# Will this change to a Trainium2 kernel pass its check?

The kernel runs 3 model parts in a row (internlm, longf, tinymoe) on the 8 cores of one Trainium2 chip. It is written with Tile and Bass and kept as a source tree under src/, which a build step joins into one file. The check builds it, runs it in the instruction-level simulator with the race detector on, and compares the outputs with a reference. The source before the change passes.

## The change

~~~diff
--- a/src/common/arena.py
+++ b/src/common/arena.py
@@ -10,12 +10,12 @@
 assert C + 3 * PIECE <= 229344
 SLOTS = [zone + n * PIECE for zone in (A, B, C) for n in range(3)]
 BANKS = {
-    0: "x transposed (chunks 0..7); internlm output, blocks 0..2; scores of longf unit 12; longf output and down; expert sum",
-    1: "x transposed (chunks 8..15); q/k transposed of tiles 3, 4; weights of unit 9; scores of longf unit 13; internlm output, blocks 3..7; longf down; expert sum",
+    0: "x transposed (chunks 0..7); scores of unit 8; internlm output, blocks 0..2; scores of longf unit 12; longf output and down; expert sum",
+    1: "x transposed (chunks 8..15); q/k transposed of tiles 3, 4; scores of unit 8; weights of unit 9; scores of longf unit 13; internlm output, blocks 3..7; longf down; expert sum",
     2: "q/k/v, even tiles; scores of unit 9; longf k of tile 1; weights of odd longf units; longf up; y0 turned back; expert sum",
     3: "q/k/v, odd tiles; scores of unit 9; longf q/v of tile 1; mix of odd longf units; longf up; y0 of tile 0 turned back; gate, even",
     4: "q/k transposed of tiles 0..2, weights of a unit transposed; x1 transposed; norms; up, even",
-    5: "scores, even units (unit 8 takes 5 and 6); longf k of tile 0; longf up; gate, odd",
+    5: "scores, even units; longf k of tile 0; longf up; gate, odd",
     6: "scores, odd units; longf q/v of tile 0; longf down; up, odd",
     7: "mix of a unit; gates of the expert layer; longf down; rows of the expert layer (5 and 6 too)",
 }
--- a/src/internlm/attend.py
+++ b/src/internlm/attend.py
@@ -4,7 +4,7 @@
     i, g = u // GROUP, u % GROUP
     if i < TILES - 1:
         return i, g, 128 * (i + 1), k.bank[5 + g], k.bank16[4]
-    two = k.every[:, 5:7] if g == 0 else k.every[:, 2:4]
+    two = k.every[:, 0:2] if g == 0 else k.every[:, 2:4]
     return i, g, 640, two.rearrange("p b n -> p (b n)"), k.bank16[1 if g else 4]
 def scores_pe(k, u):
     i, g, n, s, _ = where(k, u)
@@ -13,7 +13,7 @@
     if u < 8:
         free = [(k.s.ex, u - 1)] if u >= 2 else []
     else:
-        free = [(k.s.ex, 8)] if g == 0 else [(k.s.ve, TILES)]
+        free = [] if g == 0 else [(k.s.ve, TILES)]
     q, keys = k.t.qkT[:, g, 128 * i : 128 * i + 128], k.t.qkT[:, 2]
     softmax.scores_pe(k, u, s, [(q, keys[:, lo : min(lo + 512, n)], lo) for lo in range(0, n, 512)], [(k.t.causal, n - 128)], free)
 def max_dve(k, u):
@@ -23,7 +23,7 @@
 def weigh_dve(k, u):
     softmax.weigh_dve(k, u, where(k, u)[2])
 def turn_pe(k, u):
-    free = [(k.s.ke, TILES)] if u == 9 else [(k.s.te, u), (k.s.ke, min(u // GROUP + 1, 3))]
+    free = [(k.s.ex, 9)] if u == 9 else [(k.s.te, u), (k.s.ke, min(u // GROUP + 1, 3))]
     softmax.turn_pe(k, u, where(k, u)[2], where(k, u)[4], free)
 def turned_act(k, u):
     softmax.turned(k, u, where(k, u)[2], where(k, u)[4], k.nc.scalar)
--- a/src/internlm/output.py
+++ b/src/internlm/output.py
@@ -1,6 +1,6 @@
 from src.common.routes import CORES, EIGHT
 from src.common.stream import BIG, PARTS, RING
-from src.internlm.config import BIG_O, CHUNKS, FIRST, GROUP, LOAD_XO, OWN, STEPS, TILES, UNITS, block
+from src.internlm.config import BIG_O, CHUNKS, FIRST, GROUP, LOAD_XO, OWN, STEPS, UNITS, block
 def blocks(k, n):
     lo, hi, bank = STEPS[n]
     return k.bank[bank][:, 0 : OWN * (hi - lo)].rearrange("p (b t) -> p b t", t=OWN)
@@ -11,7 +11,7 @@
             pe.wait_ge(k.ring[j % RING], 16 * (j // RING + 1))
         for j in BIG_O:
             pe.wait_ge(k.big[j % BIG], 16 * PARTS * (j // BIG + 1))
-        pe.wait_ge(s.xe, 2 * TILES)
+        pe.wait_ge(s.ex, UNITS - 1)
     elif n == 1:
         pe.wait_ge(s.ex, UNITS + 6)
     else:
--- a/src/order/attention.py
+++ b/src/order/attention.py
@@ -46,14 +46,14 @@
     attend.scores_pe(k, 9)
     attend.mix_pe(k, 6)
     attend.turn_pe(k, 7)
-    warm.pe(k, 2, 0)
+    warm.pe(k, 2, 6)
     attend.mix_pe(k, 7)
-    warm.pe(k, 3, 0)
+    warm.pe(k, 2, 6)
     attend.turn_pe(k, 8)
     attend.turn_pe(k, 9)
-    warm.pe(k, 3, 0)
+    warm.pe(k, 2, 6)
     attend.mix_pe(k, 8)
-    warm.pe(k, 3, 0)
+    warm.pe(k, 2, 6)
     attend.mix_pe(k, 9)
     output.begin_pe(k, 0)
     for b in range(3):
@@ -82,8 +82,8 @@
     project.value_act(k, 4)
     attend.exp_act(k, 7)
     attend.turned_act(k, 6)
+    attend.exp_act(k, 8)
     attend.turned_act(k, 7)
-    attend.exp_act(k, 8)
     attend.exp_act(k, 9)
     attend.turned_act(k, 8)
     attend.turned_act(k, 9)
@@ -101,24 +101,24 @@
             attend.mixed_dve(k, u - 1)
         attend.max_dve(k, u)
         attend.max_dve(k, u + 1)
+        attend.weigh_dve(k, u)
         if i < 4:
             turn.dve(k, i + 1, 0)
-        attend.weigh_dve(k, u)
+        attend.weigh_dve(k, u + 1)
         if i < 4:
             turn.dve(k, i + 1, 1)
-        attend.weigh_dve(k, u + 1)
         attend.mixed_dve(k, u)
     project.products_dve(k, 4)
     attend.max_dve(k, 6)
     attend.max_dve(k, 7)
     attend.mixed_dve(k, 5)
     attend.weigh_dve(k, 6)
+    attend.max_dve(k, 8)
     attend.weigh_dve(k, 7)
+    attend.max_dve(k, 9)
     attend.mixed_dve(k, 6)
-    attend.max_dve(k, 8)
-    attend.max_dve(k, 9)
+    attend.weigh_dve(k, 8)
     attend.mixed_dve(k, 7)
-    attend.weigh_dve(k, 8)
     attend.weigh_dve(k, 9)
     attend.mixed_dve(k, 8)
     attend.mixed_dve(k, 9)
~~~

## Review

The diff reorders ACT and DVE in attention.py, changes the warm calls of PE, and moves the scores of unit 8 from banks 5 and 6 to banks 0 and 1, dropping their wait on ex 8. What is the order of calls on PE in src/order/attention.py, around the hunks of the diff?

~~~text
$ cat -n src/order/attention.py | sed -n '1,80p'
1	from src.common import consts, warm
2	from src.internlm import attend, gather, heads, norm, output, plan, project, turn
3	from src.longf import handover
4	from src.longf import plan as lplan
5	from src.tinymoe import plan as mplan
6	def sp(k):
7	    plan.load(k)
8	    lplan.load_heads(k)
9	    plan.load_output(k)
10	    lplan.load_output(k)
11	    lplan.load_small(k)
12	    mplan.load_small(k)
13	    mplan.load_pieces(k, 0, 1)
14	    k.here = k.nc.sync.partition_id() == 0
15	def pe(k):
16	    for i in range(2):
17	        turn.pe(k, i)
18	        project.pe(k, i, 0, 16, ("wk", "wv"))
19	    project.pe(k, 0, 0, 16, ("wq",))
20	    turn.pe(k, 2)
21	    project.pe(k, 1, 0, 16, ("wq",))
22	    for i in range(2, 5):
23	        u = 2 * (i - 2)
24	        project.pe(k, i, 0, 3)
25	        if u:
26	            attend.mix_pe(k, u - 1)
27	        heads.pe(k, i - 2)
28	        project.pe(k, i, 3, 8)
29	        attend.scores_pe(k, u)
30	        attend.scores_pe(k, u + 1)
31	        if i < 4:
32	            turn.pe(k, i + 1)
33	        project.pe(k, i, 8, 12)
34	        if i == 4:
35	            heads.pe(k, 3)
36	        attend.turn_pe(k, u)
37	        project.pe(k, i, 12, 16)
38	        attend.mix_pe(k, u)
39	        attend.turn_pe(k, u + 1)
40	    attend.scores_pe(k, 6)
41	    attend.scores_pe(k, 7)
42	    attend.mix_pe(k, 5)
43	    heads.pe(k, 4)
44	    attend.turn_pe(k, 6)
45	    attend.scores_pe(k, 8)
46	    attend.scores_pe(k, 9)
47	    attend.mix_pe(k, 6)
48	    attend.turn_pe(k, 7)
49	    warm.pe(k, 2, 0)
50	    attend.mix_pe(k, 7)
51	    warm.pe(k, 3, 0)
52	    attend.turn_pe(k, 8)
53	    attend.turn_pe(k, 9)
54	    warm.pe(k, 3, 0)
55	    attend.mix_pe(k, 8)
56	    warm.pe(k, 3, 0)
57	    attend.mix_pe(k, 9)
58	    output.begin_pe(k, 0)
59	    for b in range(3):
60	        output.block_pe(k, 0, b)
61	def act(k):
62	    lplan.load_biases(k)
63	    k.nc.scalar.preload_act_table_set("natural_log_exp_and_others")
64	    norm.act(k, 0)
65	    norm.act(k, 1)
66	    norm.act(k, 2)
67	    project.value_act(k, 0)
68	    for i in range(2, 5):
69	        u = 2 * (i - 2)
70	        heads.act(k, i - 2)
71	        project.value_act(k, i - 1)
72	        if i < 4:
73	            norm.act(k, i + 1)
74	        attend.exp_act(k, u)
75	        attend.exp_act(k, u + 1)
76	        if i == 4:
77	            heads.act(k, 3)
78	        attend.turned_act(k, u)
79	        attend.turned_act(k, u + 1)
80	    attend.exp_act(k, 6)
~~~

Lines 15 to 60 give the PE order: heads.pe(4) at 43 precedes scores 8 and 9 at 45 and 46, and turn_pe 8 and 9 sit at 52 and 53. What order do ACT and DVE follow from line 80 to the end, where the diff moves exp_act(8), max_dve and weigh_dve?

~~~text
$ cat -n src/order/attention.py | sed -n '80,150p'
80	    attend.exp_act(k, 6)
81	    heads.act(k, 4)
82	    project.value_act(k, 4)
83	    attend.exp_act(k, 7)
84	    attend.turned_act(k, 6)
85	    attend.turned_act(k, 7)
86	    attend.exp_act(k, 8)
87	    attend.exp_act(k, 9)
88	    attend.turned_act(k, 8)
89	    attend.turned_act(k, 9)
90	def dve(k):
91	    for i in range(2):
92	        for b in range(2):
93	            turn.dve(k, i, b)
94	    project.products_dve(k, 0)
95	    turn.dve(k, 2, 0)
96	    turn.dve(k, 2, 1)
97	    for i in range(2, 5):
98	        u = 2 * (i - 2)
99	        project.products_dve(k, i - 1)
100	        if u:
101	            attend.mixed_dve(k, u - 1)
102	        attend.max_dve(k, u)
103	        attend.max_dve(k, u + 1)
104	        if i < 4:
105	            turn.dve(k, i + 1, 0)
106	        attend.weigh_dve(k, u)
107	        if i < 4:
108	            turn.dve(k, i + 1, 1)
109	        attend.weigh_dve(k, u + 1)
110	        attend.mixed_dve(k, u)
111	    project.products_dve(k, 4)
112	    attend.max_dve(k, 6)
113	    attend.max_dve(k, 7)
114	    attend.mixed_dve(k, 5)
115	    attend.weigh_dve(k, 6)
116	    attend.weigh_dve(k, 7)
117	    attend.mixed_dve(k, 6)
118	    attend.max_dve(k, 8)
119	    attend.max_dve(k, 9)
120	    attend.mixed_dve(k, 7)
121	    attend.weigh_dve(k, 8)
122	    attend.weigh_dve(k, 9)
123	    attend.mixed_dve(k, 8)
124	    attend.mixed_dve(k, 9)
125	    output.dve(k, 0)
126	def pool(k):
127	    consts.pool(k)
128	    project.sums(k, 0, k.nc.gpsimd)
129	    project.sums(k, 1, k.nc.gpsimd)
130	    gather.pool(k, 0)
131	    project.sums(k, 2, k.nc.gpsimd)
132	    gather.pool(k, 1)
133	    project.sums(k, 3, k.nc.gpsimd)
134	    project.sums(k, 4, k.nc.gpsimd)
135	    gather.pool(k, 2)
136	    gather.pool(k, 3)
137	    gather.pool(k, 4)
138	    handover.pool(k)
139	    gather.sent_pool(k)
140	PROGRAMS = (consts.act, sp, pool, pe, act, dve)
~~~

Lines 80 to 125 give the ACT and DVE order; the new ACT order puts exp_act(8) ahead of turned_act(7). The bodies of these calls are in src/internlm/attend.py, which the diff edits in where, scores_pe and turn_pe. Which semaphores and tiles does each use there, and which go on to softmax?

~~~text
$ cat -n src/internlm/attend.py | sed -n '1,60p'
1	from src.common import softmax
2	from src.internlm.config import GROUP, TILES
3	def where(k, u):
4	    i, g = u // GROUP, u % GROUP
5	    if i < TILES - 1:
6	        return i, g, 128 * (i + 1), k.bank[5 + g], k.bank16[4]
7	    two = k.every[:, 5:7] if g == 0 else k.every[:, 2:4]
8	    return i, g, 640, two.rearrange("p b n -> p (b n)"), k.bank16[1 if g else 4]
9	def scores_pe(k, u):
10	    i, g, n, s, _ = where(k, u)
11	    if g == 0:
12	        k.nc.tensor.wait_ge(k.s.ke, i + 1)
13	    if u < 8:
14	        free = [(k.s.ex, u - 1)] if u >= 2 else []
15	    else:
16	        free = [(k.s.ex, 8)] if g == 0 else [(k.s.ve, TILES)]
17	    q, keys = k.t.qkT[:, g, 128 * i : 128 * i + 128], k.t.qkT[:, 2]
18	    softmax.scores_pe(k, u, s, [(q, keys[:, lo : min(lo + 512, n)], lo) for lo in range(0, n, 512)], [(k.t.causal, n - 128)], free)
19	def max_dve(k, u):
20	    softmax.max_dve(k, u, where(k, u)[3], where(k, u)[2])
21	def exp_act(k, u):
22	    softmax.exp_act(k, u, where(k, u)[3], where(k, u)[2])
23	def weigh_dve(k, u):
24	    softmax.weigh_dve(k, u, where(k, u)[2])
25	def turn_pe(k, u):
26	    free = [(k.s.ke, TILES)] if u == 9 else [(k.s.te, u), (k.s.ke, min(u // GROUP + 1, 3))]
27	    softmax.turn_pe(k, u, where(k, u)[2], where(k, u)[4], free)
28	def turned_act(k, u):
29	    softmax.turned(k, u, where(k, u)[2], where(k, u)[4], k.nc.scalar)
30	def mix_pe(k, u):
31	    i = u // GROUP
32	    softmax.mix_pe(k, u, k.bank[7][:, 0:128], [k.t.v[:, j] for j in range(i + 1)], [(k.s.ve, i + 1), (k.s.me, u)])
33	def mixed_dve(k, u):
34	    i, g = u // GROUP, u % GROUP
35	    softmax.mixed(k, u, k.bank[7][:, 0:128], k.t.mine[:, i, 128 * g : 128 * g + 128], k.nc.vector)
~~~

In the diff attend.py hands its work to softmax.scores_pe, softmax.weigh_dve, softmax.turn_pe and softmax.turned. Which waits and increments does src/common/softmax.py give them, and do they number the units so that moving exp_act(8), max_dve and weigh_dve could break a count?

~~~text
$ cat -n src/common/softmax.py | sed -n '1,75p'
1	from src.common.types import ACT, ALU, X
2	def scores_pe(k, u, s, parts, masks, free):
3	    pe = k.nc.tensor
4	    for sem, value in free:
5	        pe.wait_ge(sem, value)
6	    todo = [(a, b, lo, True) for a, b, lo in parts] + [(k.t.ident, m, lo, False) for m, lo in masks]
7	    for n, (a, b, lo, new) in enumerate(todo):
8	        last = pe.matmul(s[:, lo : lo + b.shape[-1]], a, b, start=new, stop=n == len(todo) - 1, skip_group_check=True)
9	    last.then_inc(k.s.sc, 1)
10	def max_dve(k, u, s, n):
11	    k.nc.vector.wait_ge(k.s.sc, u + 1)
12	    k.nc.vector.tensor_reduce(k.t.stat[:, u, 0:1], s[:, 0:n], X, ALU.max, negate=True).then_inc(k.s.mx, 1)
13	def exp_act(k, u, s, n):
14	    act = k.nc.scalar
15	    if u >= 2:
16	        act.wait_ge(k.s.nm, u - 1)
17	    act.wait_ge(k.s.mx, u + 1)
18	    act.activation(k.t.p[:, u % 2, 0:n], s[:, 0:n], ACT.Exp, bias=k.t.stat[:, u, 0:1], accum_out=k.t.stat[:, u, 1:2]).then_inc(k.s.ex, 1)
19	def weigh_dve(k, u, n):
20	    dve = k.nc.vector
21	    dve.wait_ge(k.s.ex, u + 1)
22	    dve.reciprocal(k.t.stat[:, u, 2:3], k.t.stat[:, u, 1:2]).then_inc(k.s.rc, 1)
23	    if u >= 2:
24	        dve.wait_ge(k.s.pt, u - 1)
25	    dve.wait_ge(k.s.rc, u + 1)
26	    dve.tensor_scalar(k.t.pn[:, u % 2, 0:n], k.t.p[:, u % 2, 0:n], k.t.stat[:, u, 2:3], None, ALU.mult).then_inc(k.s.nm, 1)
27	def turn_pe(k, u, n, bank, free):
28	    pe = k.nc.tensor
29	    for sem, value in free:
30	        pe.wait_ge(sem, value)
31	    pe.wait_ge(k.s.nm, u + 1)
32	    for lo in range(0, n, 128):
33	        last = pe.transpose(bank[:, lo : lo + 128], k.t.pn[:, u % 2, lo : lo + 128], k.t.ident)
34	    last.then_inc(k.s.pt, 1)
35	def turned(k, u, n, bank, engine):
36	    if u >= 2:
37	        engine.wait_ge(k.s.pv, u - 1)
38	    engine.wait_ge(k.s.pt, u + 1)
39	    copy = engine.tensor_copy if engine is k.nc.vector else engine.copy
40	    copy(k.t.pT[:, u % 2, 0:n], bank[:, 0:n]).then_inc(k.s.te, 1)
41	def mix_pe(k, u, mix, values, free):
42	    pe = k.nc.tensor
43	    for sem, value in free:
44	        pe.wait_ge(sem, value)
45	    pe.wait_ge(k.s.te, u + 1)
46	    for j, v in enumerate(values):
47	        last = pe.matmul(mix, v, k.t.pT[:, u % 2, 128 * j : 128 * j + 128], start=j == 0, stop=j == len(values) - 1)
48	    last.then_inc(k.s.pv, 1)
49	def mixed(k, u, mix, dst, engine):
50	    engine.wait_ge(k.s.pv, u + 1)
51	    copy = engine.tensor_copy if engine is k.nc.vector else engine.copy
52	    copy(dst, mix).then_inc(k.s.me, 1)
~~~

softmax.py lines 13 to 31 order exp, weigh and transpose by counts, and where now gives unit 8 every[:, 0:2]. The arena text of the diff names q/k transposed of tiles 3 and 4 in bank 1, and attention.py line 43 is heads.pe(4). Which engine reads those, and when does ke rise?

~~~text
$ cat -n src/internlm/heads.py | sed -n '1,40p'
1	from src.common.types import ACT
2	from src.internlm.config import SCALE, TILES
3	def turned(k, i):
4	    return k.bank16[4 if i < 3 else 1][:, 0:384].rearrange("e (h t) -> e h t", h=3)
5	def pe(k, i):
6	    pe, t = k.nc.tensor, k.t
7	    if i in (1, 2):
8	        pe.wait_ge(k.s.te, 2 * i)
9	    if i == 3:
10	        pe.wait_ge(k.s.xe, 2 * TILES)
11	    if i >= 1:
12	        pe.wait_ge(k.s.ke, i)
13	    pe.wait_ge(k.s.ra, i + 1)
14	    for h in range(3):
15	        last = pe.transpose(turned(k, i)[:, h], t.qk[:, i % 2, h], t.ident)
16	    last.then_inc(k.s.kt, 1)
17	def act(k, i):
18	    a, t = k.nc.scalar, k.t
19	    a.wait_ge(k.s.kt, i + 1)
20	    rows = turned(k, i)
21	    a.activation(t.qkT[:, 0:2, 128 * i : 128 * i + 128], rows[:, 0:2], ACT.Copy, scale=SCALE)
22	    a.copy(t.qkT[:, 2, 128 * i : 128 * i + 128], rows[:, 2]).then_inc(k.s.ke, 1)
~~~

The diff moves turn.dve behind weigh_dve, drops the xe wait of output, and the arena text puts x transposed in banks 0 and 1. What do turn.pe and turn.dve in src/internlm/turn.py wait for, which bank does each use, and where does xe rise?

~~~text
$ cat -n src/internlm/turn.py | sed -n '1,40p'
1	from src.common.stream import RING
2	from src.common.types import ALU
3	from src.internlm.config import CHUNKS, LOAD_GAIN, LOAD_X
4	def pe(k, i):
5	    pe, t, j = k.nc.tensor, k.t, LOAD_X[i]
6	    if i == 0:
7	        pe.wait_ge(k.s.idl, 16)
8	    pe.wait_ge(k.ring[j % RING], 16 * (j // RING + 1))
9	    chunks = t.x[:, i].rearrange("t (p c) -> t c p", c=CHUNKS)
10	    for b in range(2):
11	        if i >= 1:
12	            pe.wait_ge(k.s.xe, 2 * (i - 1) + b + 1)
13	        for c in range(8):
14	            last = pe.transpose(k.bank16[b][:, 128 * c : 128 * c + 128], chunks[:, 8 * b + c], t.ident)
15	        last.then_inc(k.s.tx, 1)
16	def dve(k, i, b):
17	    dve, t = k.nc.vector, k.t
18	    if i == 0 and b == 0:
19	        dve.wait_ge(k.ring[LOAD_GAIN % RING], 16 * (LOAD_GAIN // RING + 1))
20	    if i >= 2:
21	        dve.wait_ge(k.s.acc, i - 1)
22	    dve.wait_ge(k.s.tx, 2 * i + b + 1)
23	    gain = t.gain[:, 8 * b : 8 * b + 8].unsqueeze(2).to_broadcast([128, 8, 128])
24	    dve.tensor_tensor(t.hT[:, i % 2, 8 * b : 8 * b + 8], k.bank16[b].rearrange("p (c t) -> p c t", c=8), gain, ALU.mult).then_inc(k.s.xe, 1)
~~~

heads.py line 4 puts q/k of tiles 3 and 4 in bank 1, ACT copies it at 21 and 22 and ke rises at 22; turn.py line 24 lets xe rise on DVE after reading banks 0 and 1. Which further lines of src name a PSUM bank, or call or define warm.pe with its bank argument?

~~~text
$ grep -rnE 'k\.bank|k\.every|bank16|\bevery\b|warm\.pe|BANKS' src
src/tinymoe/gates.py:18:    pe.matmul(k.bank[7][:, 0 : EXPERTS * TOKENS], t.ones[0:TOKENS, :], t.diag.rearrange("t e u -> t (e u)"), start=True, stop=True).then_inc(s.gq, 1)
src/tinymoe/gates.py:22:    dve.tensor_copy(t.gb.rearrange("p e t -> p (e t)"), k.bank[7][:, 0 : EXPERTS * TOKENS]).then_inc(s.gp, 1)
src/tinymoe/down.py:9:        y = k.bank[b][0:TOKENS]
src/tinymoe/experts.py:6:    return k.bank[BANK[kind][e % 2]][:, 0 : BLOCKS * TOKENS]
src/tinymoe/reduce.py:10:    k.nc.vector.tensor_copy(k.t.part[:, 512 * b : 512 * b + 512], k.bank[b][0:TOKENS]).then_inc(k.s.pd, 1)
src/tinymoe/reduce.py:14:    k.nc.scalar.copy(k.t.part[:, 512 * b : 512 * b + 512], k.bank[b][0:TOKENS]).then_inc(k.s.pa, 1)
src/tinymoe/enter.py:13:    k.nc.tensor.matmul(k.bank[4][:, 388:389], k.t.pair, k.t.ln[:, 4:5], start=True, stop=True).then_inc(k.s.rq, 1)
src/tinymoe/enter.py:17:    a.activation(t.ln[:, 5:6], k.bank[4][:, 388:389], ACT.Ln, scale=1.0 / HALF, bias=t.eps6).then_inc(rq, 1)
src/tinymoe/enter.py:30:            out = k.bank[7][32 * h : 32 * h + 32, ROWS * c : ROWS * c + ROWS]
src/tinymoe/enter.py:35:    k.nc.vector.tensor_copy(k.t.hown.rearrange("p c t -> p (c t)"), k.bank[7][0:64, 0 : ROWS * CHUNKS]).then_inc(k.s.hw, 1)
src/tinymoe/enter.py:55:        pe.matmul(k.bank[5 + r][:, 0 : ROWS * CHUNKS], t.rep[0:64, :], t.hx[:, r], start=True, stop=True).then_inc(s.hr, 1)
src/tinymoe/enter.py:61:        rows = k.bank[5 + r][:, 0 : ROWS * CHUNKS].rearrange("p (c t) -> p c t", c=CHUNKS)
src/main.py:27:            done[begun, 1] = [k.every, *(k.t.tensors[n] for n in sorted(k.t.used - set(outputs)))]
src/main.py:34:    k.bank, k.bank16, k.every = arena.banks(nc)
src/internlm/turn.py:14:            last = pe.transpose(k.bank16[b][:, 128 * c : 128 * c + 128], chunks[:, 8 * b + c], t.ident)
src/internlm/turn.py:24:    dve.tensor_tensor(t.hT[:, i % 2, 8 * b : 8 * b + 8], k.bank16[b].rearrange("p (c t) -> p c t", c=8), gain, ALU.mult).then_inc(k.s.xe, 1)
src/internlm/output.py:6:    return k.bank[bank][:, 0 : OWN * (hi - lo)].rearrange("p (b t) -> p b t", t=OWN)
src/internlm/project.py:7:    pe, t, acc = k.nc.tensor, k.t, k.bank[2 + i % 2]
src/internlm/project.py:31:    heads = k.bank[2 + i % 2][:, 0:384].rearrange("t (h e) -> t h e", h=3)
src/internlm/project.py:49:    a.activation(t.v[:, i], k.bank[2 + i % 2][:, 384:512], ACT.Copy, scale=t.rms[:, i : i + 1]).then_inc(k.s.ve, 1)
src/internlm/attend.py:6:        return i, g, 128 * (i + 1), k.bank[5 + g], k.bank16[4]
src/internlm/attend.py:7:    two = k.every[:, 5:7] if g == 0 else k.every[:, 2:4]
src/internlm/attend.py:8:    return i, g, 640, two.rearrange("p b n -> p (b n)"), k.bank16[1 if g else 4]
src/internlm/attend.py:32:    softmax.mix_pe(k, u, k.bank[7][:, 0:128], [k.t.v[:, j] for j in range(i + 1)], [(k.s.ve, i + 1), (k.s.me, u)])
src/internlm/attend.py:35:    softmax.mixed(k, u, k.bank[7][:, 0:128], k.t.mine[:, i, 128 * g : 128 * g + 128], k.nc.vector)
src/internlm/deliver.py:10:            last = pe.transpose(k.bank16[bank][0:n, 128 * b : 128 * b + 128], src[:, b], t.ident)
src/internlm/deliver.py:17:        src = k.bank16[bank][0:rows]
src/internlm/heads.py:4:    return k.bank16[4 if i < 3 else 1][:, 0:384].rearrange("e (h t) -> e h t", h=3)
src/common/warm.py:4:        k.nc.tensor.matmul(k.bank[bank], k.t.ident, rows, start=True, stop=True)
src/common/arena.py:12:BANKS = {
src/common/arena.py:31:    every = nc.alloc_psum_tensor("banks", [128, 8, 512], F32)
src/common/arena.py:32:    return [every[:, b] for b in range(8)], [every[:, b].bitcast(BF) for b in range(8)], every[:]
src/common/layernorm.py:11:    return k.bank[4][:, 384:386]
src/order/longf.py:5:    warm.pe(k, 20, 6)
src/order/longf.py:49:    warm.pe(k, 20, 6)
src/order/longf.py:99:    warm.pe(k, 20, 6)
src/order/mlp.py:19:    warm.pe(k, 3, 6)
src/order/mlp.py:24:    warm.pe(k, 6, 6)
src/order/mlp.py:31:    warm.pe(k, 16, 5)
src/order/mlp.py:33:    warm.pe(k, 8, 5)
(61 lines in all)
~~~

The diff drops waits on ex, ke and xe and adds waits of ex at 9; heads.py line 22 and turn.py line 24 raise ke and xe. Where in the whole of src are ex, xe, ke, ve and ra named, and can another increment meet the new waits?

~~~text
$ grep -rnE '\bs\.(ex|xe|ke|ve|ra|acc)\b' src
src/tinymoe/plan.py:23:        return [(s.tx, 2 * TILES), (s.sq, 3 * TILES), (s.acc, TILES)]
src/internlm/turn.py:12:            pe.wait_ge(k.s.xe, 2 * (i - 1) + b + 1)
src/internlm/turn.py:21:        dve.wait_ge(k.s.acc, i - 1)
src/internlm/turn.py:24:    dve.tensor_tensor(t.hT[:, i % 2, 8 * b : 8 * b + 8], k.bank16[b].rearrange("p (c t) -> p c t", c=8), gain, ALU.mult).then_inc(k.s.xe, 1)
src/internlm/output.py:14:        pe.wait_ge(s.xe, 2 * TILES)
src/internlm/output.py:16:        pe.wait_ge(s.ex, UNITS + 6)
src/internlm/project.py:10:        pe.wait_ge(k.s.ve, i - 1)
src/internlm/project.py:13:            pe.wait_ge(k.s.xe, 2 * i + c // 8 + 1)
src/internlm/project.py:21:        last.then_inc(k.s.acc, 1)
src/internlm/project.py:28:        dve.wait_ge(k.s.ra, i - 1)
src/internlm/project.py:30:    dve.wait_ge(k.s.acc, i + 1)
src/internlm/project.py:44:    engine.tensor_tensor(qk[:, :, 64:128], rot[:, 2], rot[:, 3], ALU.add).then_inc(k.s.ra, 1)
src/internlm/project.py:49:    a.activation(t.v[:, i], k.bank[2 + i % 2][:, 384:512], ACT.Copy, scale=t.rms[:, i : i + 1]).then_inc(k.s.ve, 1)
src/internlm/attend.py:12:        k.nc.tensor.wait_ge(k.s.ke, i + 1)
src/internlm/attend.py:14:        free = [(k.s.ex, u - 1)] if u >= 2 else []
src/internlm/attend.py:16:        free = [(k.s.ex, 8)] if g == 0 else [(k.s.ve, TILES)]
src/internlm/attend.py:26:    free = [(k.s.ke, TILES)] if u == 9 else [(k.s.te, u), (k.s.ke, min(u // GROUP + 1, 3))]
src/internlm/attend.py:32:    softmax.mix_pe(k, u, k.bank[7][:, 0:128], [k.t.v[:, j] for j in range(i + 1)], [(k.s.ve, i + 1), (k.s.me, u)])
src/internlm/heads.py:10:        pe.wait_ge(k.s.xe, 2 * TILES)
src/internlm/heads.py:12:        pe.wait_ge(k.s.ke, i)
src/internlm/heads.py:13:    pe.wait_ge(k.s.ra, i + 1)
src/internlm/heads.py:22:    a.copy(t.qkT[:, 2, 128 * i : 128 * i + 128], rows[:, 2]).then_inc(k.s.ke, 1)
src/common/softmax.py:18:    act.activation(k.t.p[:, u % 2, 0:n], s[:, 0:n], ACT.Exp, bias=k.t.stat[:, u, 0:1], accum_out=k.t.stat[:, u, 1:2]).then_inc(k.s.ex, 1)
src/common/softmax.py:21:    dve.wait_ge(k.s.ex, u + 1)
src/longf/output.py:10:    pe.wait_ge(s.ex, FIRST_UNIT + UNITS)
src/longf/project.py:18:        pe.wait_ge(s.ex, 10)
src/longf/attend.py:15:        free = {2: [(k.s.ys, 2)], 3: [(k.s.te, FIRST_UNIT)], 4: [(k.s.ex, u - 3)], 5: [(k.s.ex, u - 3)]}.get(u - FIRST_UNIT, [])
~~~

The greps show that ex rises at softmax.py 18, xe at turn.py 24, ke at heads.py 22, and that warm.py line 4 fills a bank. How does src/internlm/project.py, named by them at lines 7 to 49, hold banks 2 and 3 against scores of unit 9, and does products_dve end before them?

~~~text
$ cat -n src/internlm/project.py | sed -n '1,55p'
1	from src.common.stream import RING
2	from src.common.types import ACT, ALU
3	from src.internlm.config import CHUNKS, LOAD_SIN, LOAD_W
4	COLUMNS = {"wk": (256, 384), "wv": (384, 512), "wq": (0, 256)}
5	ALL = ("wk", "wv", "wq")
6	def pe(k, i, lo, hi, parts=ALL):
7	    pe, t, acc = k.nc.tensor, k.t, k.bank[2 + i % 2]
8	    if lo == 0 and i >= 2:
9	        pe.wait_ge(k.s.rp, i - 1)
10	        pe.wait_ge(k.s.ve, i - 1)
11	    for c in range(lo, hi):
12	        if c % 8 == 0:
13	            pe.wait_ge(k.s.xe, 2 * i + c // 8 + 1)
14	            for w in parts if i == 0 else ():
15	                j = LOAD_W[w][c // 8]
16	                pe.wait_ge(k.ring[j % RING], 16 * (j // RING + 1))
17	        for w in parts:
18	            a, b = COLUMNS[w]
19	            last = pe.matmul(acc[:, a:b], t.hT[:, i % 2, c], getattr(t, w)[:, c], start=c == 0 and w == "wk", stop=c == CHUNKS - 1, skip_group_check=True)
20	    if hi == CHUNKS and "wq" in parts:
21	        last.then_inc(k.s.acc, 1)
22	def products_dve(k, i):
23	    dve, t = k.nc.vector, k.t
24	    if i == 0:
25	        for j in (LOAD_SIN - 1, LOAD_SIN):
26	            dve.wait_ge(k.ring[j % RING], 16 * (j // RING + 1))
27	    if i >= 2:
28	        dve.wait_ge(k.s.ra, i - 1)
29	    dve.wait_ge(k.s.sq, 3 * i + 3)
30	    dve.wait_ge(k.s.acc, i + 1)
31	    heads = k.bank[2 + i % 2][:, 0:384].rearrange("t (h e) -> t h e", h=3)
32	    lo, hi = heads[:, :, 0:64], heads[:, :, 64:128]
33	    cos, sin = (t.cs[:, n, i].unsqueeze(1).to_broadcast([128, 3, 64]) for n in range(2))
34	    for n, (part, turn) in enumerate(((lo, cos), (hi, sin), (hi, cos), (lo, sin))):
35	        last = dve.scalar_tensor_tensor(t.rot[:, i % 2, n], part, t.rms[:, i : i + 1], turn, ALU.mult, ALU.mult)
36	    last.then_inc(k.s.rp, 1)
37	def sums(k, i, engine):
38	    t = k.t
39	    if i >= 2:
40	        engine.wait_ge(k.s.kt, i - 1)
41	    engine.wait_ge(k.s.rp, i + 1)
42	    rot, qk = t.rot[:, i % 2], t.qk[:, i % 2]
43	    engine.tensor_tensor(qk[:, :, 0:64], rot[:, 0], rot[:, 1], ALU.subtract)
44	    engine.tensor_tensor(qk[:, :, 64:128], rot[:, 2], rot[:, 3], ALU.add).then_inc(k.s.ra, 1)
45	def value_act(k, i):
46	    a, t = k.nc.scalar, k.t
47	    a.wait_ge(k.s.sq, 3 * i + 3)
48	    a.wait_ge(k.s.rp, i + 1)
49	    a.activation(t.v[:, i], k.bank[2 + i % 2][:, 384:512], ACT.Copy, scale=t.rms[:, i : i + 1]).then_inc(k.s.ve, 1)
~~~

attention.py line 73 puts norm.act(i + 1) before exp_act(u), and weigh_dve now stands ahead of turn.dve on DVE. Does src/internlm/norm.py make ACT wait for anything that turn.dve delivers, which would close a ring?

~~~text
$ cat -n src/internlm/norm.py | sed -n '1,40p'
1	from src.common.consts import EPS
2	from src.common.stream import RING
3	from src.common.types import ACT
4	from src.internlm.config import LOAD_X, WIDTH
5	def act(k, i):
6	    a, t, sq, j = k.nc.scalar, k.t, k.s.sq, LOAD_X[i]
7	    if i == 0:
8	        a.wait_ge(k.s.con, EPS)
9	    a.wait_ge(k.ring[j % RING], 16 * (j // RING + 1))
10	    a.activation(t.junk, t.x[:, i], ACT.Square, accum_out=t.ssq[:, i : i + 1]).then_inc(sq, 1)
11	    a.wait_ge(sq, 3 * i + 1)
12	    a.activation(t.lnv[:, i : i + 1], t.ssq[:, i : i + 1], ACT.Ln, scale=1.0 / WIDTH, bias=t.eps6).then_inc(sq, 1)
13	    a.wait_ge(sq, 3 * i + 2)
14	    a.activation(t.rms[:, i : i + 1], t.lnv[:, i : i + 1], ACT.Exp, scale=-0.5).then_inc(sq, 1)
~~~

The diff has output.begin_pe wait for ex at UNITS - 1 instead of xe, and its blocks take the bank from STEPS, imported from src/internlm/config.py. What are UNITS, TILES, GROUP and STEPS there, and so which unit does that wait cover and which bank do blocks 0 to 2 fill?

~~~text
$ cat -n src/internlm/config.py | sed -n '1,45p'
1	TOKENS, WIDTH, HEAD = 640, 2048, 128
2	TILES = 5
3	CHUNKS = 16
4	GROUP = 2
5	SCALE = 0.088388348
6	UNITS = TILES * GROUP
7	FIRST = 32
8	OWN = FIRST + 128
9	RANGES = ((0, 384), (768, 640))
10	BLOCKS = 8
11	STEPS = ((0, 3, 0), (3, 6, 1), (6, 8, 1))
12	LOAD_X = (0, 6, 9, 12, 13)
13	LOAD_GAIN = 1
14	LOAD_W = {"wk": (2, 4), "wv": (3, 5), "wq": (7, 8)}
15	LOAD_SIN = 11
16	LOAD_XO = 17
17	LOADS = 18
18	BIG_O = (0, 1, 2, 3)
19	def block(ap, b):
20	    return ap[:, 0:384].rearrange("p (q b) -> p b q", b=3)[:, b] if b < 3 else ap[:, 128 * b : 128 * b + 128]
21	def tile_of(rank):
22	    return 1 + rank // 2
23	def columns_of(rank):
24	    (a, n), (b, m) = RANGES
25	    return [(a + n * (rank % 2), 0, n), (b + m * (rank % 2), n, m)]
~~~

config.py lines 2 to 11 give UNITS 10, so the new wait is ex at 9, and blocks 0 to 2 lie in bank 0. norm.py waits for no turn.dve. Does src/internlm/output.py still use the dropped name TILES, and how do its blocks start in bank 0?

~~~text
$ cat -n src/internlm/output.py | sed -n '1,60p'
1	from src.common.routes import CORES, EIGHT
2	from src.common.stream import BIG, PARTS, RING
3	from src.internlm.config import BIG_O, CHUNKS, FIRST, GROUP, LOAD_XO, OWN, STEPS, TILES, UNITS, block
4	def blocks(k, n):
5	    lo, hi, bank = STEPS[n]
6	    return k.bank[bank][:, 0 : OWN * (hi - lo)].rearrange("p (b t) -> p b t", t=OWN)
7	def begin_pe(k, n):
8	    pe, t, s, y, (lo, hi, _) = k.nc.tensor, k.t, k.s, blocks(k, n), STEPS[n]
9	    if n == 0:
10	        for j in range(LOAD_XO - 3, LOAD_XO + 1):
11	            pe.wait_ge(k.ring[j % RING], 16 * (j // RING + 1))
12	        for j in BIG_O:
13	            pe.wait_ge(k.big[j % BIG], 16 * PARTS * (j // BIG + 1))
14	        pe.wait_ge(s.xe, 2 * TILES)
15	    elif n == 1:
16	        pe.wait_ge(s.ex, UNITS + 6)
17	    else:
18	        pe.wait_ge(s.ys, 3)
19	    for b in range(lo, hi):
20	        pe.matmul(y[:, b - lo, 0:FIRST], block(t.xo0, b), t.ident[0:FIRST, 0:FIRST], start=b == lo, stop=False, skip_group_check=True)
21	    for b in range(lo, hi):
22	        pe.matmul(y[:, b - lo, FIRST:OWN], block(t.xo, b), t.ident, start=False, stop=False, skip_group_check=True)
23	    if n == 0:
24	        pe.wait_ge(s.x1r0, EIGHT * CORES * GROUP)
25	        pe.wait_ge(s.x1r1, EIGHT * CORES * GROUP)
26	def block_pe(k, n, b):
27	    pe, t, y, (lo, hi, _) = k.nc.tensor, k.t, blocks(k, n), STEPS[n]
28	    for c in range(CHUNKS):
29	        last = pe.matmul(y[:, b - lo], block(t.wo[:, c], b), t.mixT[:, c // 2, c % 2], start=False, stop=c == CHUNKS - 1, skip_group_check=True)
30	    if b == hi - 1:
31	        last.then_inc(k.s.oo, 1)
32	def dve(k, n):
33	    dve, t, y, (lo, hi, _) = k.nc.vector, k.t, blocks(k, n), STEPS[n]
34	    dve.wait_ge(k.s.oo, n + 1)
35	    own = dve.tensor_copy(t.yT[:, lo:hi], y[:, :, FIRST:OWN])
36	    if n == 0:
37	        own.then_inc(k.s.ys, 1)
38	    dve.tensor_copy(t.yT0[:, lo:hi], y[:, :, 0:FIRST]).then_inc(k.s.ys, 1)
~~~

In the lines printed, output.py names TILES at line 3, the import, and at line 14, its one use; the diff removes both. Lines 20 to 22 open bank 0 with start on the first block alone. The lines printed leave no hazard firing. Does the changed kernel build without a ring of waits, stay free of races and match the reference?

## Verdict

1. The change puts scores of unit 8 in banks 0 and 1, drops ex 8, warms bank 6 and reorders ACT and DVE.
2. Banks 0 and 1 against x: turn.py 24 reads them on DVE and raises xe; project.py 13 makes PE await it before scores 8. Closed.
3. Bank 1 against q/k: ACT reads it at heads.py 21 and 22; attend.py 12 awaits ke 5. Closed.
4. turn_pe(9) overwrites bank 1, the output blocks bank 0: both await ex 9, exp of unit 8, itself behind max 8 through mx 9. Closed.
5. Scores 9 in banks 2 and 3: ve 5 covers the value reads; products_dve(4) is covered by rp, ra and heads.pe(4). Closed.
6. Warm in bank 6: turn_pe(7) awaits nm 8, which follows ex 8. Closed.
7. Buffers: exp 8 awaits nm 7, weigh 8 awaits pt 7, turn_pe(8) te 8. Closed.
8. Heaviest risk, a ring: max 8 needs scores 8, behind turn_pe(6), which needs weigh 6, ahead on DVE. Exp 8 precedes turned_act(7) but needs neither weigh 7 nor mix 7. Weigh 8, now before mixed 7, awaits ex 9 of exp 8, pt 7 of turn_pe(6) and rc 9 of its own reciprocal; ahead of it on DVE, mixed 6 awaits mix 6. In the loop norm.act awaits nothing of turn.dve; turn.pe(i + 1) awaits xe of tile i, from before the loop for tile 2 and from the pass before for tile 3. No ring.
9. Longf's own PE order was not opened; longf/project.py 18 still awaits ex 10. Likely harmless.

Forecast: passes.

## The check

~~~text
tile_stack_internlm_longf_tinymoe.py: 42 modules, 1604 lines
Relative error of output 0 in the simulator: 3.439e-03
Relative error of output 1 in the simulator: 5.692e-03
Relative error of output 2 in the simulator: 6.726e-03
1 passed
~~~

## What the pass rests on

The changed kernel passed, which agrees with the forecast but does not show why. Its scores of unit 8 stay in bank 0 while PE issues warm matmuls, so the choice of bank 6 for these carries weight. If just the warm call after turn_pe(7) goes back to bank 0, does the check report a race with exp_act(8)?

The bank of the warm call between turn_pe(7) and mix_pe(7) keeps bank 0 whole until exp_act(8) has read the scores of unit 8. warm.py line 4 fills the whole bank. turn_pe(7) awaits nm 8, which lies behind max_dve(8) on DVE, so the maximum is covered; mix_pe(6) awaits te 7, which turned_act(6) raises before exp_act(8). No PE wait up to that point reaches ex 9. With bank 0 the PE write and the ACT read of bank 0 have no order between them, and a data race should be reported.

~~~diff
--- a/src/order/attention.py
+++ b/src/order/attention.py
@@ -46,7 +46,7 @@
     attend.scores_pe(k, 9)
     attend.mix_pe(k, 6)
     attend.turn_pe(k, 7)
-    warm.pe(k, 2, 6)
+    warm.pe(k, 2, 0)
     attend.mix_pe(k, 7)
     warm.pe(k, 2, 6)
     attend.turn_pe(k, 8)
~~~

Data race: the race detector likely raises RaceCondition on the PSUM tensor banks, between the warm matmul of PE in bank 0 and the Exp activation of ACT for unit 8.

~~~text
tile_stack_internlm_longf_tinymoe.py: 42 modules, 1604 lines
E   concourse.bass_interp.WorkerRaceCondition: Worker process crashed during simulation: 1 (exit code 1), 2 (exit code 1), 3 (exit code 1), 4 (exit code 1), 5 (exit code 1), 6 (exit code 1), 7 (exit code 1), 8 (exit code 1)
E   Worker 1 raised bass_rust.PsumBankConflict: PSUM bank conflict (core 0): PE WRITE(banks) and the earlier Activation READ(banks) both use PSUM bank 0, partitions 0-31, and nothing orders them: the earlier instruction is Activation instruction #52 and engine PE is only synchronized with Activation instructions through #51. Two engines may not access one 2048-byte PSUM bank within the same 32-partition quadrant at the same time, reads included and whether or not their bytes overlap (here partitions 0-127 on Activation and 0-127 on PE): the bank is one single-ported RAM per partition and the hardware does not arbitrate. On trn2 the NEFF runs to completion and NRT reports TRAINIUM_NC_ERROR_TYPE_PSUM_COLLISION (NRT_EXEC_COMPLETED_WITH_ERR, code 1004), a colliding read can return corrupted data and a colliding Activation or DVE write is mostly dropped; measured for every pairing of a PE write, an Activation read or write and a DVE read or write in one block, clean across quadrants and across banks. Order the two with a semaphore wait, or put them on different banks. (neuron-cc's schedul
E   Prior Instruction I-11420 : ACT Activation wait:S[mx]>=9 out=[dt.bfloat16@timed_kernel/p_118_set:[[1280, 128], [1, 640]], dt.float32@timed_kernel/stat_112_set+33:[[64, 128], [1, 1]]] in=[dt.float32@banks_set:[[4096, 128], [1, 640]], dt.float32@timed_kernel/stat_112_set+32:[[64, 128], [1, 1]], 1, 0] func=ActivationFunctionType.Exp  update:S[ex]++1 layer=timed_kernel
E   Current Instruction I-11199 :  PE Matmult out=[dt.float32@banks_set:[[4096, 128], [1, 512]]] in=[dt.bfloat16@timed_kernel/ident_94_set:[[128, 128], [0, 4], [1, 128]], dt.bfloat16@timed_kernel/ident_94_set:[[128, 128], [1, 128]]] start_tensor_calc=True stop_tensor_calc=True tile_size=(128, 128) tile_position=(0, 0)  layer=timed_kernel
E   Prior READ AP: PhysicalAccessPattern(ap=[[4096, 128], [1, 640]], offset=0, dtype=dt.float32, dynamic_ap_info=None, memref='banks', memsetref='banks_set', shape_register=None, bass_ap=None)
E   Current WRITE AP: PhysicalAccessPattern(ap=[[4096, 128], [1, 512]], offset=0, dtype=dt.float32, dynamic_ap_info=None, memref='banks', memsetref='banks_set', shape_register=None, bass_ap=None)
E   Prior Instruction Traceback:
E     File "test_sim_stack_internlm_longf_tinymoe.py", line 1161, in test_tile_stack_internlm_longf_tinymoe
E       _rtest()
E     File "test_sim_stack_internlm_longf_tinymoe.py", line 867, in test_tile_stack_internlm_longf_tinymoe
E       _ret = tile_stack_internlm_longf_tinymoe_kernel(tc, ins, outs)
E     File "src/main.py:41, in tile_stack_internlm_longf_tinymoe_kernel
E       section(k, name, programs, begun and getattr(k.s, begun), {n: getattr(k.s, sem) for n, sem in outputs.items()})
E     File "src/main.py:25, in section
E       program(k)
E     File "src/order/attention.py:85, in order_attention__act
E       internlm_attend__exp_act(k, 8)
E     File "src/internlm/attend.py:22, in internlm_attend__exp_act
E       common_softmax__exp_act(k, u, internlm_attend__where(k, u)[3], internlm_attend__where(k, u)[2])
E     File "src/common/softmax.py:18, in common_softmax__exp_act
E       act.activation(k.t.p[:, u % 2, 0:n], s[:, 0:n], common_types__ACT.Exp, bias=k.t.stat[:, u, 0:1], accum_out=k.t.stat[:, u, 1:2]).then_inc(k.s.ex, 1)
E   Current Instruction Traceback:
E     File "test_sim_stack_internlm_longf_tinymoe.py", line 1161, in test_tile_stack_internlm_longf_tinymoe
E       _rtest()
E     File "test_sim_stack_internlm_longf_tinymoe.py", line 867, in test_tile_stack_internlm_longf_tinymoe
E       _ret = tile_stack_internlm_longf_tinymoe_kernel(tc, ins, outs)
E     File "src/main.py:41, in tile_stack_internlm_longf_tinymoe_kernel
E       section(k, name, programs, begun and getattr(k.s, begun), {n: getattr(k.s, sem) for n, sem in outputs.items()})
E     File "src/main.py:25, in section
E       program(k)
E     File "src/order/attention.py:49, in order_attention__pe
E       common_warm__pe(k, 2, 0)
E     File "src/common/warm.py:4, in common_warm__pe
E       k.nc.tensor.matmul(k.bank[bank], k.t.ident, rows, start=True, stop=True)
E   (The other workers' errors are in this exception's `raised`, and on stderr.)
1 failed
~~~

## Why

In the changed kernel, where in src/internlm/attend.py puts the scores of unit 8 in bank 0 and part of bank 1. The warm calls of attention.py write bank 6; turn_pe(7), ahead of the first, awaits nm 8, which follows max_dve(7) and exp_act(7), both readers of unit 7's scores there. With that first call alone returned to bank 0, the check failed: worker 1 raised PsumBankConflict, with nothing ordering PE's warm write after exp_act(8)'s read of bank 0. This isolates the bank of that call; the waits on ke 5, xe 10 and ex 9 are not isolated by these runs. In these runs, warm writes held where earlier reads of their bank were ordered before them, and failed in bank 0 with exp_act(8)'s read unordered.

Read before the verdict: src/order/attention.py:1-80, src/order/attention.py:80-150, src/internlm/attend.py:1-60, src/common/softmax.py:1-75, src/internlm/heads.py:1-40, src/internlm/turn.py:1-40, src/internlm/project.py:1-55, src/internlm/norm.py:1-40, src/internlm/config.py:1-45, src/internlm/output.py:1-60.
